# Will this change to a Trainium2 kernel pass its check?

The kernel runs 3 model parts in a row (fnetb, mingru, cerebras) on the 8 cores of one Trainium2 chip. It is written with Tile and Bass and kept as a source tree under src/, which a build step joins into one file. The check builds it, runs it in the instruction-level simulator with the race detector on, and compares the outputs with a reference. The source before the change passes.

## The change

~~~diff
--- a/src/cerebras/softmax.py
+++ b/src/cerebras/softmax.py
@@ -8,7 +8,7 @@
         env.put(weights=[env.arena.take("cerebras.weights", i) for i in range(2)], new_weights={}, inverse={})
     weights = env.get("weights")[head]
     peak, fresh, total = small("peak"), small("fresh"), small("total")
-    nc.vector.reduce_max(peak[:], scores[:], axis=env.axis_x)
+    env.marks.set("scores", nc.vector.reduce_max(peak[:], scores[:], axis=env.axis_x))
     nc.vector.tensor_scalar(peak[:], peak[:], new[:], -1.0, ALU.max, ALU.mult)
     fourfold = scores[:].rearrange("p (i j) -> p j i", j=4).unsqueeze(2).broadcast_to([P, 4, 4, 32])
     nc.scalar.activation(weights[:], fourfold, ACT.Exp, bias=peak[:], accum_out=total[:])
--- a/src/common/consts.py
+++ b/src/common/consts.py
@@ -74,8 +74,9 @@
         nc, arena = self.env.nc, self.env.arena
         short = arena.take("const.place_short", parts=1)
         nc.vector.tensor_copy(short[:], self.place_row[:])
-        ps = arena.bank("place", 0, [9])
-        nc.tensor.matmul(ps[:], self.ones[:], short[:], start=True, stop=True)
-        self.place = arena.take("const.place")
-        nc.vector.tensor_copy(self.place[:], ps[:])
+        self.place_sums = arena.bank("place", 0, [9])
+        nc.tensor.matmul(self.place_sums[:], self.ones[:], short[:], start=True, stop=True)
+    def keep_place(self):
+        self.place = self.env.arena.take("const.place")
+        self.env.nc.vector.tensor_copy(self.place[:], self.place_sums[:])
 
--- a/src/common/outputs.py
+++ b/src/common/outputs.py
@@ -1,16 +1,19 @@
 from concourse import mybir
 from src.common.env import BF16, CORES, P
 from src.common.exchange import cores
+from src.common.ordering import wait_for
 def make_box(env, index):
     box = env.nc.dram_tensor(f"box_{index}", [P, CORES, env.outs[index].shape[1]], BF16)
     env.put(**{f"box_{index}": box})
     return box[:, :, :]
-def store_tokens(env, index, y):
+def store_tokens(env, index, y, mark=None):
     nc, box = env.nc, env.get(f"box_{index}")
     rows = env.outs[index].rearrange("(r p) d -> p r d", p=P)
     for _, rank in cores(env.tc, mybir.EngineType.SP):
         if rank == 0:
-            nc.sync.dma_start(out=rows[:, 0, :], in_=y)
+            first = nc.sync.dma_start(out=rows[:, 0, :], in_=y)
+            if mark:
+                wait_for(env, first.ins, env.marks[mark], "the queues are kept free until then")
             nc.sync.dma_start(out=rows[:, 1:, :], in_=box[:, 1:, :])
 def store_columns(env, index, y, box):
     nc = env.nc
--- a/src/schedule.py
+++ b/src/schedule.py
@@ -69,12 +69,13 @@
     ("m.load", mingru_loads.load_up_and_down),
     ("c.load", values_in(5, 9)),
     ("f.norm_b", norm_b),
+    ("m.place", lambda env: env.consts.keep_place()),
     ("warm", warm(8, 1)),
     ("m.norm_a", mingru_norm_a),
     ("m.scans", scans_and_ends),
     ("m.side", side_branch),
     ("m.weigh", weigh_scans),
-    ("c.keys", keys_turned(2, "aaaaaa")),
+    ("c.keys", keys_turned(2, "aaaaaaaa")),
     ("c.bias", cerebras_loads.pick_biases),
     ("warm", warm(10, 1)),
     ("m.start", start_states),
@@ -84,7 +85,8 @@
     ("m.finish", finish_scans),
     ("m.out", out_proj),
     ("hold", hold("m.theirs")),
-    ("m.norm_m", lambda env: mingru_norm_m(env, keys_turned(8, "aaaa"))),
+    ("c.keys", keys_turned(10, "aa")),
+    ("m.norm_m", lambda env: mingru_norm_m(env, keys_turned(12, "aaaa"))),
     ("c.load", keys_in(8, 12)),
     ("c.load", values_in(0, 5)),
     ("c.load", values_in(9, 11)),
@@ -92,16 +94,14 @@
     ("c.clear", clear_spread),
     ("m.down", mingru_down),
     ("c.clear", cerebras_norms.clear_slots),
-    ("c.keys", keys_turned(12, "aaaaaa")),
+    ("c.keys", keys_turned(16, "aaaaa")),
     ("c.hand_over", hand_over),
-    ("c.keys", keys_turned(18, "dadada")),
+    ("c.keys", keys_turned(21, "dad")),
     ("warm", warm(24)),
     ("c.norm_a", cerebras_norms.norm_a),
     ("hold", hold("x")),
     ("c.load", values_in(11, 12)),
     ("c.load", cerebras_loads.load_out),
-    ("f.store", lambda env: store_tokens(env, 0, env.get("y0")[:])),
-    ("m.store", lambda env: store_tokens(env, 1, env.get("y1")[:])),
     ("c.load", cerebras_loads.load_up),
     ("c.query", query_and_key),
     ("c.query", spread_query),
@@ -110,6 +110,8 @@
     ("c.scores", lambda env: scores(env, 0)),
     ("c.scores", lambda env: scores(env, 1)),
     ("c.softmax", lambda env: softmax(env, 0)),
+    ("f.store", lambda env: store_tokens(env, 0, env.get("y0")[:], "scores")),
+    ("m.store", lambda env: store_tokens(env, 1, env.get("y1")[:])),
     ("c.value", value),
     ("c.softmax", lambda env: softmax(env, 1)),
     ("c.weights", lambda env: spread_weights(env, 0)),
~~~

## Review

The diff splits the place computation in src/common/consts.py, so the bank named place is now read later, by keep_place, after f.norm_b. Which lines of src/ name the place bank, the place tiles, the bank and take methods, and who else claims bank slots under that pool?

~~~text
$ grep -rnE 'place|\.bank\(|def bank|def take|keep_place' src
src/schedule.py:65:    ("m.place", lambda env: env.consts.spread_place()),
src/common/halves.py:11:            ps = env.arena.bank("other", c)
src/common/halves.py:24:        ps = env.arena.bank("own", c)[:, :CHUNK]
src/common/arena.py:17:    "columns": (7, 2, 3), "rows": (0, 1), "heads": (6,), "place": (7,),
src/common/arena.py:36:        return f"{name.replace('.', '_')}_{self.serial}"
src/common/arena.py:37:    def take(self, name, copy=0, parts=P):
src/common/arena.py:43:    def take_all(self, name):
src/common/arena.py:45:    def bank(self, purpose, turn=0, shape=(512,), dtype=F32, parts=P):
src/common/tables.py:5:    ps = env.arena.bank("warm", turn, [192])
src/common/consts.py:11:    "place_row": ("const", 1024, [9], F32),
src/common/consts.py:17:    "place_short": ("const", 7552, [9], BF16),
src/common/consts.py:18:    "place": ("const", 7584, [9], F32),
src/common/consts.py:26:def place_table():
src/common/consts.py:45:        self.load_place()
src/common/consts.py:63:    def load_place(self):
src/common/consts.py:65:        table = env.nc.inline_tensor(place_table(), name="places")
src/common/consts.py:68:        self.place_row = env.arena.take("const.place_row", parts=1)
src/common/consts.py:69:        sem = env.tc.alloc_semaphore("place")
src/common/consts.py:70:        with env.tc.tile_critical(done={(sem, 32): [self.place_row[:], self.x_own[:]]}):
src/common/consts.py:72:            env.nc.scalar.dma_start(out=self.place_row[:], in_=table[bass.ds(number, 1), :]).then_inc(sem, 16)
src/common/consts.py:73:    def spread_place(self):
src/common/consts.py:75:        short = arena.take("const.place_short", parts=1)
src/common/consts.py:76:        nc.vector.tensor_copy(short[:], self.place_row[:])
src/common/consts.py:77:        ps = arena.bank("place", 0, [9])
src/common/consts.py:79:        self.place = arena.take("const.place")
src/common/consts.py:80:        nc.vector.tensor_copy(self.place[:], ps[:])
src/common/vectors.py:41:    sums = env.arena.bank("columns", part, [count(COLUMNS[first:last])])
src/common/vectors.py:56:    turned = env.arena.bank("heads", 0, [2, 3], dtype=BF16)
src/common/vectors.py:64:        ps = env.arena.bank(purpose, turn, [step])
src/common/turns.py:5:    turned = env.arena.bank(purpose, turn, [len(blocks), rows], BF16)
src/common/turns.py:12:    turned = [env.arena.bank("turn", i, [(blocks + 1) // 2, P], BF16) for i in range(2)]
src/common/pipeline.py:13:    return [env.arena.bank(purpose, i, shape) for i in range(len(BANKS[purpose]))]
src/fnetb/transform.py:15:    sums = [env.arena.bank("mix", j, [2, 256]) for j in range(3)]
src/fnetb/transform.py:27:    outs = [env.arena.bank("width", c) for c in range(2)]
src/mingru/chain.py:18:    nc, take, place = env.nc, env.arena.take, env.consts.place
src/mingru/chain.py:28:    nc.vector.tensor_scalar(ends[:, 1, :], either[:, 0, :], place[:, EVEN : EVEN + 1], None, ALU.mult)
src/mingru/chain.py:29:    nc.vector.scalar_tensor_tensor(ends[:, 1, :], either[:, 1, :], place[:, ODD : ODD + 1], ends[:, 1, :], ALU.mult, ALU.add)
src/mingru/chain.py:33:    nc, small, place = env.nc, env.arena.small, env.consts.place
src/mingru/chain.py:36:    before, after = (place[:, i : i + 3].unsqueeze(2).broadcast_to([P, 3, N]) for i in (BEFORE, NOT_BEFORE))
src/mingru/chain.py:48:    first = place[:, EVEN : EVEN + 2].unsqueeze(2).broadcast_to([P, 2, N])
(58 lines in all)
~~~

The grep showed that src/common/arena.py:17 puts place in bank 7, in the same tuple list as columns, and line 45 defines bank. What else do the bank table and bank, take and small methods say about bank 7 and tags?

~~~text
$ cat -n src/common/arena.py | sed -n '1,75p'
1	from math import prod
2	from concourse import bass
3	from src.common.env import BF16, F32, P
4	ZONES = {
5	    "const": (0, 8192),
6	    "key": (8192, 49152),
7	    "val": (57344, 49152),
8	    "wa": (106496, 36864),
9	    "wb": (143360, 36864),
10	    "act": (180224, 30720),
11	    "zero": (210944, 384),
12	}
13	SIZE = {BF16: 2, F32: 4}
14	BANK_BYTES = 2048
15	BANKS = {
16	    "time": (0, 1), "mix": (2, 3, 4), "width": (5, 6),
17	    "columns": (7, 2, 3), "rows": (0, 1), "heads": (6,), "place": (7,),
18	    "turn": (0, 1), "keys": (6, 7, 0, 1),
19	    "up": (0, 1, 2, 3), "gate": (0, 1), "update": (2, 3),
20	    "other": (2, 3), "own": (4, 5),
21	    "query": (0, 1), "key": (4, 5), "new": (6, 7), "scores": (2, 3), "value": (0, 1), "weights": (4, 5),
22	    "attended": (0, 1), "mixed": (6, 7), "out": (0,), "down": (4, 5, 6), "sum": (0,), "bias": (7,), "warm": (7, 1),
23	}
24	class Arena:
25	    def __init__(self, tc, stack, plans):
26	        self.sbuf = stack.enter_context(tc.tile_pool(name="arena", bufs=1))
27	        self.psum = stack.enter_context(tc.tile_pool(name="banks", bufs=1, space=bass.MemoryType.PSUM))
28	        self.small_pool = stack.enter_context(tc.tile_pool(name="small", bufs=2))
29	        self.plan = {f"{layer}.{name}": spec for layer, plan in plans.items() for name, spec in plan.items()}
30	        for name, (zone, at, shape, dtype, *copies) in self.plan.items():
31	            need = prod(shape) * SIZE[dtype] * (copies[0] if copies else 1)
32	            assert at % 32 == 0 and at + need <= ZONES[zone][1], f"{name} does not fit in zone {zone}: {at} + {need}"
33	        self.serial = 0
34	    def label(self, name):
35	        self.serial += 1
36	        return f"{name.replace('.', '_')}_{self.serial}"
37	    def take(self, name, copy=0, parts=P):
38	        zone, at, shape, dtype, *copies = self.plan[name]
39	        assert copy < (copies[0] if copies else 1)
40	        offset = ZONES[zone][0] + at + copy * prod(shape) * SIZE[dtype]
41	        label = self.label(name)
42	        return self.sbuf.tile([parts, *shape], dtype, name=label, tag=label, offset=offset)
43	    def take_all(self, name):
44	        return [self.take(name, i) for i in range(self.plan[name][4])]
45	    def bank(self, purpose, turn=0, shape=(512,), dtype=F32, parts=P):
46	        assert prod(shape) * SIZE[dtype] <= BANK_BYTES
47	        label = self.label(f"ps_{purpose}")
48	        bank = BANKS[purpose][turn % len(BANKS[purpose])]
49	        return self.psum.tile([parts, *shape], dtype, name=label, tag=label, offset=bank * BANK_BYTES)
50	    def small(self, tag, shape, dtype=F32, parts=P):
51	        return self.small_pool.tile([parts, *shape], dtype, name=tag, tag=tag)
~~~

The same grep showed spread_place at src/schedule.py:65, outside the hunks of the diff. What is the full order of steps between the place matmul and the new keep_place, and around the moved stores and key turns?

~~~text
$ cat -n src/schedule.py | sed -n '48,127p'
48	    ("m.load", mingru_loads.load_gates),
49	    ("warm", warm(36)),
50	    ("f.turn", turn_time),
51	    ("f.mix_time", mix_time),
52	    ("f.mix_width", mix_width),
53	    ("c.load", keys_in(0, 2)),
54	    ("m.load", mingru_loads.load_side_and_out),
55	    ("c.load", keys_in(2, 4)),
56	    ("m.load", mingru_loads.load_gate),
57	    ("c.load", keys_in(4, 7)),
58	    ("f.columns", lambda env: spread_columns(env, 0)),
59	    ("f.columns", lambda env: spread_columns(env, 1)),
60	    ("f.norm_a", fnetb_norm_a),
61	    ("table", table(ACT.Gelu_apprx_tanh)),
62	    ("f.up", fnetb_up),
63	    ("f.down", fnetb_down),
64	    ("f.rows", fnetb_loads.spread_rows),
65	    ("m.place", lambda env: env.consts.spread_place()),
66	    ("table", table(ACT.Silu)),
67	    ("c.keys", keys_turned(0, "aa")),
68	    ("f.columns", lambda env: spread_columns(env, 2)),
69	    ("m.load", mingru_loads.load_up_and_down),
70	    ("c.load", values_in(5, 9)),
71	    ("f.norm_b", norm_b),
72	    ("warm", warm(8, 1)),
73	    ("m.norm_a", mingru_norm_a),
74	    ("m.scans", scans_and_ends),
75	    ("m.side", side_branch),
76	    ("m.weigh", weigh_scans),
77	    ("c.keys", keys_turned(2, "aaaaaa")),
78	    ("c.bias", cerebras_loads.pick_biases),
79	    ("warm", warm(10, 1)),
80	    ("m.start", start_states),
81	    ("c.load", keys_in(7, 8)),
82	    ("c.load", cerebras_loads.load_q),
83	    ("c.load", cerebras_loads.load_kv),
84	    ("m.finish", finish_scans),
85	    ("m.out", out_proj),
86	    ("hold", hold("m.theirs")),
87	    ("m.norm_m", lambda env: mingru_norm_m(env, keys_turned(8, "aaaa"))),
88	    ("c.load", keys_in(8, 12)),
89	    ("c.load", values_in(0, 5)),
90	    ("c.load", values_in(9, 11)),
91	    ("m.gate_up", gate_up),
92	    ("c.clear", clear_spread),
93	    ("m.down", mingru_down),
94	    ("c.clear", cerebras_norms.clear_slots),
95	    ("c.keys", keys_turned(12, "aaaaaa")),
96	    ("c.hand_over", hand_over),
97	    ("c.keys", keys_turned(18, "dadada")),
98	    ("warm", warm(24)),
99	    ("c.norm_a", cerebras_norms.norm_a),
100	    ("hold", hold("x")),
101	    ("c.load", values_in(11, 12)),
102	    ("c.load", cerebras_loads.load_out),
103	    ("f.store", lambda env: store_tokens(env, 0, env.get("y0")[:])),
104	    ("m.store", lambda env: store_tokens(env, 1, env.get("y1")[:])),
105	    ("c.load", cerebras_loads.load_up),
106	    ("c.query", query_and_key),
107	    ("c.query", spread_query),
108	    ("c.new", new_scores),
109	    ("table", table(ACT.Exp)),
110	    ("c.scores", lambda env: scores(env, 0)),
111	    ("c.scores", lambda env: scores(env, 1)),
112	    ("c.softmax", lambda env: softmax(env, 0)),
113	    ("c.value", value),
114	    ("c.softmax", lambda env: softmax(env, 1)),
115	    ("c.weights", lambda env: spread_weights(env, 0)),
116	    ("c.weights", lambda env: spread_weights(env, 1)),
117	    ("table", table(ACT.Gelu_apprx_tanh)),
118	    ("c.mix", lambda env: weighted_sum(env, 0)),
119	    ("c.mix", lambda env: weighted_sum(env, 1)),
120	    ("c.mix", mix),
121	    ("c.bias", cerebras_loads.spread_bias_down),
122	    ("warm", warm(28)),
123	    ("c.out", cerebras_out),
124	    ("warm", warm(50)),
125	    ("c.norm_m", cerebras_norms.norm_m),
126	    ("hold", hold("x2")),
127	    ("c.load", cerebras_loads.load_down),
~~~

src/common/arena.py:17-18 puts columns turn 0, place and keys turn 1 all in bank 7, and src/schedule.py:67 runs keys_turned(0, "aa") between the place matmul at line 65 and the new keep_place after line 71. Where are keys_turned, hand_over, marks, wait_for and hold defined, and who uses them?

~~~text
$ grep -rnE 'keys_turned|def (hand_over|hold|wait_for|keys_in|values_in|norm_b|gate_up|mingru_norm_m|softmax|clear_spread)|\bmarks\b|wait_for|store_tokens|keys_left' src
src/schedule.py:14:from src.common.outputs import store_columns, store_tokens
src/schedule.py:31:def keys_in(first, last):
src/schedule.py:33:def keys_turned(first, engines):
src/schedule.py:35:def values_in(first, last):
src/schedule.py:37:def hold(mark):
src/schedule.py:67:    ("c.keys", keys_turned(0, "aa")),
src/schedule.py:77:    ("c.keys", keys_turned(2, "aaaaaa")),
src/schedule.py:87:    ("m.norm_m", lambda env: mingru_norm_m(env, keys_turned(8, "aaaa"))),
src/schedule.py:95:    ("c.keys", keys_turned(12, "aaaaaa")),
src/schedule.py:97:    ("c.keys", keys_turned(18, "dadada")),
src/schedule.py:103:    ("f.store", lambda env: store_tokens(env, 0, env.get("y0")[:])),
src/schedule.py:104:    ("m.store", lambda env: store_tokens(env, 1, env.get("y1")[:])),
src/common/halves.py:21:        env.marks.set(mark, nc.gpsimd.tensor_copy(spot[:], theirs[:, 0:1]))
src/common/outputs.py:8:def store_tokens(env, index, y):
src/common/stream.py:2:from src.common.ordering import wait_for
src/common/stream.py:13:    def hold(self, mark):
src/common/stream.py:14:        self.holder = self.env.marks[mark]
src/common/stream.py:23:            wait_for(self.env, section, self.holder, "the stream is held")
src/common/env.py:14:        self.marks = Marks()
src/common/ordering.py:3:def wait_for(env, later, earlier, why):
src/fnetb/norm_b.py:6:def norm_b(env):
src/fnetb/norm_b.py:10:    env.marks.set("f.sums", add_halves(env, own, theirs, total))
src/mingru/chain.py:38:    env.marks.set("ends", nc.vector.tensor_tensor(a[:], product, before, ALU.mult))
src/mingru/out_proj.py:13:    env.marks.set("m.sums", add_halves(env, own, theirs, x1))
src/mingru/gate_up.py:6:def gate_up(env):
src/cerebras/hand_over.py:3:def hand_over(env):
src/cerebras/scores.py:4:def clear_spread(env):
src/cerebras/softmax.py:3:def softmax(env, head):
src/cerebras/norms.py:17:    env.marks.set("x", centered)
src/cerebras/norms.py:26:    env.marks.set("x2", nc.vector.bn_aggr(moments[:], all_x2[:, :, COLS:].bitcast(F32)))
~~~

The definitions are at src/schedule.py:33 (keys_turned) and 37 (hold), src/common/ordering.py:3 (wait_for) and src/common/env.py:14 (marks); hand_over is at src/cerebras/hand_over.py:3. Which lines of src/schedule.py, src/common/ordering.py and the key cache hold words about turns, marks and priority?

~~~text
$ grep -rnE 'schedule.py|class Marks|class KeyCache|def (set|__getitem__|turn|turn_\w+|load_\w+)\(|turn_key|turn\(|"keys"|key_cache|\.keys\b|add_dep\w*|priority|\.wait_op|add_instruction_dep\w*|class \w*Cache' src
src/schedule.py:6:from src.cerebras.cache import load_keys, load_values, turn_keys
src/schedule.py:34:    return lambda env: turn_keys(env, range(first, first + len(engines)), engines)
src/schedule.py:67:    ("c.keys", keys_turned(0, "aa")),
src/schedule.py:77:    ("c.keys", keys_turned(2, "aaaaaa")),
src/schedule.py:95:    ("c.keys", keys_turned(12, "aaaaaa")),
src/schedule.py:97:    ("c.keys", keys_turned(18, "dadada")),
src/common/arena.py:18:    "turn": (0, 1), "keys": (6, 7, 0, 1),
src/common/stream.py:36:    def __getitem__(self, k):
src/common/tables.py:1:def load_table(env, function):
src/common/consts.py:63:    def load_place(self):
src/common/vectors.py:18:def load_vectors(env, engine):
src/common/vectors.py:55:def turn_heads(env):
src/common/turns.py:3:def turn_blocks(env, purpose, turn, blocks):
src/common/turns.py:9:def turn_out(env, row, outs, gain, bias=None):
src/common/ordering.py:5:class Marks:
src/common/ordering.py:8:    def set(self, name, instruction):
src/common/ordering.py:10:    def __getitem__(self, name):
src/fnetb/loads.py:3:def load_transform(env):
src/fnetb/loads.py:14:def load_up(env):
src/fnetb/loads.py:16:def load_down(env):
src/fnetb/transform.py:5:def turn_time(env):
src/mingru/loads.py:1:def load_named(env, *names):
src/mingru/loads.py:4:def load_gates(env):
src/mingru/loads.py:6:def load_side_and_out(env):
src/mingru/loads.py:8:def load_gate(env):
src/mingru/loads.py:10:def load_up_and_down(env):
src/cerebras/cache.py:14:def load_values(env, chunks):
src/cerebras/cache.py:24:def load_keys(env, chunks):
src/cerebras/cache.py:37:def turn_keys(env, groups, engines):
src/cerebras/cache.py:38:    keys, raw = env.live.setdefault("keys", {}), env.get("raw_keys")
src/cerebras/cache.py:44:        turned = turn_blocks(env, "keys", group, [raw[chunk][:, 8 * half + t, :] for t in range(8)])
src/cerebras/scores.py:15:    keys, spread = env.get("keys", "spread_q")
src/cerebras/loads.py:4:def load_projection(env, name):
src/cerebras/loads.py:10:def load_q(env):
src/cerebras/loads.py:12:def load_kv(env):
src/cerebras/loads.py:15:def load_out(env):
src/cerebras/loads.py:19:def load_up(env):
src/cerebras/loads.py:21:def load_down(env):
~~~

src/schedule.py:34 and src/cerebras/cache.py:37-44 give turn_keys, whose line 44 passes the group number as turn of the keys tuple, so group 1 takes bank 7. What do the loads and turn_keys do with raw, key and value memory, and which engine copies out?

~~~text
$ cat -n src/cerebras/cache.py | sed -n '1,58p'
1	from concourse import bass
2	from src.common.env import ACT, P
3	from src.common.turns import turn_blocks
4	QUADS = 4
5	FULL = 8
6	KEY_CHUNKS = (8, 4)
7	RAW = [("raw_key", 0), ("raw_key", 1), ("raw_key", 2), ("raw_key", 3), ("raw_val", 0), ("raw_val", 1), ("raw_val", 2),
8	       ("raw_key", 0), ("raw_wa", 0), ("raw_wa", 1), ("raw_wa", 2), ("raw_wa", 3)]
9	def one_head(env, source, shared):
10	    parity = env.consts.parity(env.nc.sync)
11	    if shared:
12	        return source[bass.ds(parity * 64, 64), 1:2, :, :].rearrange("n o t e -> (n o) t e")
13	    return source[:, bass.ds(parity * 2, 1), :, :].rearrange("n o t e -> (n o) t e")
14	def load_values(env, chunks):
15	    n = 4 * QUADS
16	    for chunk in chunks:
17	        tile = env.arena.take("cerebras.values", chunk)
18	        env.live.setdefault("values", {})[chunk] = tile
19	        shared = chunk >= FULL
20	        first = n * (chunk - FULL * shared)
21	        head = one_head(env, env.ins["cerebras_v_past"], shared)[first : first + n]
22	        rows = head.rearrange("(g s) (i j) e -> s i g (j e)", s=4, j=4)
23	        env.stream.load(tile, [(tile[s * 32 : (s + 1) * 32].rearrange("p g j e -> p g (j e)"), rows[s]) for s in range(4)])
24	def load_keys(env, chunks):
25	    for chunk in chunks:
26	        name, slot = RAW[chunk]
27	        tile = env.arena.take(f"cerebras.{name}", slot)
28	        env.live.setdefault("raw_keys", {})[chunk] = tile
29	        shared = chunk >= KEY_CHUNKS[0]
30	        head = one_head(env, env.ins["cerebras_k_past"], shared)
31	        if shared:
32	            first = 16 * (chunk - KEY_CHUNKS[0])
33	            pieces = [(tile[h * 64 : (h + 1) * 64], head[:, h * 64 + first : h * 64 + first + 16, :]) for h in range(2)]
34	        else:
35	            pieces = [(tile[:], head[:, 16 * chunk : 16 * (chunk + 1), :])]
36	        env.stream.load(tile, pieces)
37	def turn_keys(env, groups, engines):
38	    keys, raw = env.live.setdefault("keys", {}), env.get("raw_keys")
39	    for group, engine in zip(groups, engines, strict=True):
40	        chunk, half = divmod(group, 2)
41	        head = int(chunk >= KEY_CHUNKS[0])
42	        if head not in keys:
43	            keys[head] = env.arena.take(("cerebras.keys_full", "cerebras.keys_shared")[head])
44	        turned = turn_blocks(env, "keys", group, [raw[chunk][:, 8 * half + t, :] for t in range(8)])
45	        first = 8 * (group - 2 * KEY_CHUNKS[0] * head)
46	        if head:
47	            out = keys[1][:].rearrange("p n (h t) -> p h n t", h=2)[:, :, :, first : first + 8]
48	            source = turned[:].rearrange("p t (h n) -> p h n t", h=2)
49	        else:
50	            out, source = keys[0][:, :, first : first + 8], turned[:].rearrange("p t n -> p n t")
51	        env.nc.vector.tensor_copy(out, source) if engine == "d" else env.nc.scalar.activation(out, source, ACT.Copy)
~~~

The copies at src/cerebras/cache.py:44-51 take the bank by group, so groups 0 and 1 claim banks 6 and 7 and the full 2048 bytes likely overlap the place tile, whose copy now comes later. How does lib/concourse handle tiles of explicit offset that overlap a live tile: release, wait or refusal?

~~~text
$ grep -rnE 'overlap|offset: *(int|Optional)|already released|released tile|use.after.release|Deadlock|deadlock|def release|def tile\(' lib/concourse
(library or docs, not printed)
~~~

The library list reached lib/concourse/tile_scheduler.py, which names a deadlock exception and slot waits, and those lines did not show how tiles at given offsets are released. What do docs say of a tile's release, of an explicit offset and of a slot shared by two tiles?

~~~text
$ grep -rnE 'offset=|explicit offset|release[sd]?\b.*(tile|slot|read|last)|last (use|read|access)|slot wait' docs
(library or docs, not printed)
~~~

The list pointed to docs/trainium-docs/programming-models/02-tile.md:46-66, where overlapping tiles at given offsets still get waits at a first write. For a tile that is still to be read when an overlapping tile is written, does the page state a deadlock, a stale read or a silent permission?

~~~text
$ cat -n docs/trainium-docs/programming-models/02-tile.md | sed -n '44,68p'
(library or docs, not printed)
~~~

The page says, in line 48, of tiles placed with offset=, that the first write of a tile waits for the last use of those written before it on its bytes. The changed softmax sets mark scores in both of its calls, and the moved store of y0 waits for that mark; does src/common/ordering.py permit a second set, and what does wait_for add?

~~~text
$ cat -n src/common/ordering.py | sed -n '1,30p'
1	from concourse import mybir
2	SYNC = mybir.DependencyInfo(mybir.DependencyClass.Sync, mybir.DependencyReason.DATA)
3	def wait_for(env, later, earlier, why):
4	    env.tc.add_manual_dep(later, earlier.name, SYNC, reason=why)
5	class Marks:
6	    def __init__(self):
7	        self.named = {}
8	    def set(self, name, instruction):
9	        self.named[name] = getattr(instruction, "ins", instruction)
10	    def __getitem__(self, name):
11	        return self.named[name]
~~~

Line 9 of src/common/ordering.py permits a second set, and line 4 only adds a manual dependency; the second set follows the store in the new schedule. Does src/ fix instruction order with manual_schedule, on which engines do columns, transposes and norm_b work, and where are y0 and y1 placed?

~~~text
$ grep -rnE 'manual_schedule|TileContext|\by[01]\b|nc\.\w+\.transpose|tensor\.matmul\((sums|ps)|\bsums\b|"f\.sums"|bn_aggr|def (add_halves|turn_blocks|spread_columns)' src
src/main.py:25:        stack.enter_context(tc.manual_schedule())
src/schedule.py:103:    ("f.store", lambda env: store_tokens(env, 0, env.get("y0")[:])),
src/schedule.py:104:    ("m.store", lambda env: store_tokens(env, 1, env.get("y1")[:])),
src/schedule.py:135:    with env.tc.manual_schedule():
src/common/halves.py:30:def add_halves(env, own, theirs, out):
src/common/tables.py:7:        env.nc.tensor.matmul(ps[:], env.consts.zeros[:, :128], env.consts.zeros[:], start=True, stop=True)
src/common/consts.py:78:        nc.tensor.matmul(ps[:], self.ones[:], short[:], start=True, stop=True)
src/common/vectors.py:38:def spread_columns(env, part):
src/common/vectors.py:41:    sums = env.arena.bank("columns", part, [count(COLUMNS[first:last])])
src/common/vectors.py:43:    v.waiting.append((tile, sums))
src/common/vectors.py:48:            env.nc.tensor.matmul(sums[:, at + k : at + k + 1], row[:, begin:][:, every(n, k, 0, size)], env.consts.ones[:, :1],
src/common/vectors.py:53:    tile, sums = env.consts.vectors.waiting.pop(0)
src/common/vectors.py:54:    env.nc.vector.tensor_copy(tile[:], sums[:])
src/common/vectors.py:57:    env.nc.tensor.transpose(turned[:].rearrange("p v h -> p (v h)"), env.consts.vectors.heads[:], env.consts.ident[:6, :6])
src/common/vectors.py:65:        nc.tensor.matmul(ps[:], env.consts.ones[:], env.consts.row(name, first, step), start=True, stop=True)
src/common/turns.py:3:def turn_blocks(env, purpose, turn, blocks):
src/common/turns.py:7:        env.nc.tensor.transpose(turned[:, i, :], block, env.consts.ident[:rows, :rows])
src/common/turns.py:15:        nc.tensor.transpose(source, row[:, every(blocks, m)], env.consts.ident[:])
src/common/pipeline.py:10:        last = env.nc.tensor.matmul(ps, left, right, start=i == 0, stop=i == len(pairs) - 1)
src/common/norms.py:15:    nc.vector.bn_aggr(moments[:], stats[:])
src/fnetb/norm_b.py:10:    env.marks.set("f.sums", add_halves(env, own, theirs, total))
src/fnetb/norm_b.py:15:    env.put(y0=y)
src/fnetb/transform.py:15:    sums = [env.arena.bank("mix", j, [2, 256]) for j in range(3)]
src/fnetb/transform.py:18:            nc.tensor.matmul(sums[m // 2][:, m % 2, :], x[k // 2][:, k % 2, every(BLOCKS, m)], turned[:, k, :],
src/fnetb/transform.py:22:        nc.vector.tensor_copy(mixed[:, 2 * j : 2 * j + 2, :P], sums[j][:, :, :P])
src/fnetb/transform.py:23:        nc.scalar.activation(mixed[:, 2 * j : 2 * j + 2, P:], sums[j][:, :, P:], ACT.Copy, scale=-1.0)
src/mingru/norm_m.py:11:        port.go(port.swap(h[OWN][:]), port.to_box(env.get("y0")[:]))
src/mingru/norm_a.py:9:        rms_columns(env, env.get("y0")[:], normed[:], outs, "mingru_g_a", EPS)
src/mingru/finish.py:9:    env.put(y1=y)
src/mingru/out_proj.py:5:    y0, trail, w_o = env.get("y0", "trail", "mingru_w_o")
src/mingru/out_proj.py:9:        add_to(env, out, env.consts.ident[:], y0[:, cols])
src/mingru/out_proj.py:13:    env.marks.set("m.sums", add_halves(env, own, theirs, x1))
src/cerebras/mix.py:20:    env.live.setdefault("sums", {})[head] = ps
src/cerebras/mix.py:23:    v, new, inverse, sums = env.get("v", "new_weights", "inverse", "sums")
src/cerebras/mix.py:28:            nc.vector.scalar_tensor_tensor(v[:, head, :], v[:, head, :], new[head][:], sums[head][:], ALU.mult, ALU.add)
src/cerebras/hand_over.py:7:        y1 = env.get("y1")
src/cerebras/hand_over.py:8:        port.go(port.from_first(y1[:], lambda: env.nc.gpsimd.tensor_copy(x[:], y1[:])), port.to_box(y1[:]))
src/cerebras/scores.py:31:        nc.tensor.matmul(ps[:], q[:, head, :], k[:, head, :], start=True, stop=True)
src/cerebras/softmax.py:25:        nc.tensor.transpose(turned[:, j, :], weights[:, j].rearrange("p d i -> p (d i)"), env.consts.ident[:])
src/cerebras/norms.py:26:    env.marks.set("x2", nc.vector.bn_aggr(moments[:], all_x2[:, :, COLS:].bitcast(F32)))
~~~

src/main.py:25 and src/schedule.py:135 enter manual_schedule; columns are summed by nc.tensor (vectors.py:48) and copied by nc.vector (54); the lines did not show where y0 and y1 lie. Does norm_b, which precedes keep_place, need work that stands behind key group 1 on nc.tensor or nc.scalar?

~~~text
$ cat -n src/fnetb/norm_b.py | sed -n '1,24p'
1	from src.common.env import ALU
2	from src.common.halves import add_halves
3	from src.common.norms import mean_and_rstd
4	from src.common.vectors import keep_columns
5	from src.fnetb.config import CHUNK, EPS
6	def norm_b(env):
7	    nc = env.nc
8	    (own, theirs), gain, bias = env.get("fnetb_sums", "fnetb_gain", "fnetb_bias")
9	    total, y = env.arena.take("fnetb.sum"), env.arena.take("fnetb.y")
10	    env.marks.set("f.sums", add_halves(env, own, theirs, total))
11	    moments, rstd = mean_and_rstd(env, [total[:, c * CHUNK : (c + 1) * CHUNK] for c in range(2)], EPS)
12	    nc.vector.scalar_tensor_tensor(total[:], total[:], moments[:, 0:1], gain[:], ALU.subtract, ALU.mult)
13	    nc.vector.scalar_tensor_tensor(y[:], total[:], rstd[:], bias[:], ALU.mult, ALU.add)
14	    keep_columns(env)
15	    env.put(y0=y)
~~~

src/fnetb/norm_b.py:14 calls keep_columns as its last nc.vector work, and src/common/vectors.py:53-54 copies a waiting PSUM tile there, so norm_b likely needs nc.tensor work behind key group 1. Does the check end in a cycle of waits over bank 7, as the traced lines suggest?

## Verdict

1. The change moves the copy of the place sums from src/schedule.py:65 to a step after norm_b (line 71), and moves both stores behind softmax 0.
2. Before, consts.py:77-80 wrote and read bank 7 in one step, ahead of line 67.
3. Bank 7: arena.py:17-18 gives it to place and to keys turn 1. cache.py:44 passes the group as turn, so group 1 of keys_turned(0, "aa") claims it while place is unread. The Tile page says that a first write waits for the earlier tile's last use, now keep_place.
4. Engine order: main.py:25 and schedule.py:135 use manual_schedule. On nc.tensor the transposes of group 1 (turns.py:7) stand ahead of the matmuls of spread_columns 2 (vectors.py:48). On nc.vector the copy by keep_columns (norm_b.py:14, vectors.py:54) stands ahead of keep_place. Group 1 waits for keep_place, keep_place stands behind keep_columns, keep_columns waits for the matmuls, and they stand behind group 1. That is a cycle. That norm_b pops part 2 is likely; the pops of parts 0 and 1 were not read.
5. Marks: ordering.py:9 permits a second set, and the store comes between both sets, so it takes head 0's mark.
6. Key groups: the new ranges still run from 0 to 23; each chunk's load stands earlier in schedule.py.
7. Open: the bytes of y0 and y1 until the later stores, and the queue behind the held store. The cycle in step 4 weighs most.

Forecast: deadlock.

## The check

~~~text
tile_stack_fnetb_mingru_cerebras.py: 50 modules, 1559 lines
E   concourse.bass_interp.DeadlockException: Deadlock detected!
E   Tile mingru_w_up_89_1234 (needed by I-5245, InstRemoteWaitInc from src/common/stream.py:18) is waiting for a slot of tag 'mingru_w_up_89' (without tag= or offset=, a tile's tag is its name) of pool 'arena' (bufs=1); live tiles on the bytes of that tag's free slots: const_column_rows_2_10_132.
E   Tile ps_keys_86_1166 (needed by I-1167, InstMatmult from src/common/turns.py:7) is waiting for a slot of tag 'ps_keys_86' (without tag= or offset=, a tile's tag is its name) of pool 'banks' (bufs=1); live tiles on the bytes of that tag's free slots: ps_place_83_1149.
E   If tiles on the same bytes must be live at the same time, give one of them other bytes, for example with offset= or a larger ring window.
Core 0 deadlocked waiting for tile slot mingru_w_up_89_1234 (space=SB, bytes=786432, tag=Some("mingru_w_up_89_arena_95")) in I-5245
Core 0 deadlocked waiting for tile slot ps_keys_86_1166 (space=PSUM, bytes=262144, tag=Some("ps_keys_86_banks_98")) in I-1167
(cores stuck: [0]; every core's waits and its program are in check.log)
1 failed
~~~

## Finding the cause

The check names ps_keys_86 waiting for ps_place_83 and a held column_rows_2 tile, so the cycle over bank 7 is the cause and keep_place is the late use. Another bank for place needs its earlier users to be done: what do src/common/vectors.py:38-70 read and keep from the columns and rows banks?

~~~text
$ cat -n src/common/vectors.py | sed -n '36,72p'
36	            engine.dma_start(out=out, in_=in_).then_inc(sem, 16)
37	    return SimpleNamespace(where=where, heads=heads, waiting=[])
38	def spread_columns(env, part):
39	    v = env.consts.vectors
40	    first, last = CUTS[part : part + 2]
41	    sums = env.arena.bank("columns", part, [count(COLUMNS[first:last])])
42	    tile = env.arena.take(f"const.columns_{part}")
43	    v.waiting.append((tile, sums))
44	    at = 0
45	    for name, n in COLUMNS[first:last]:
46	        row, begin, size = v.where[name]
47	        for k in range(n):
48	            env.nc.tensor.matmul(sums[:, at + k : at + k + 1], row[:, begin:][:, every(n, k, 0, size)], env.consts.ones[:, :1],
49	                                 start=True, stop=True)
50	        v.where[name] = (tile, at, n)
51	        at += n
52	def keep_columns(env):
53	    tile, sums = env.consts.vectors.waiting.pop(0)
54	    env.nc.vector.tensor_copy(tile[:], sums[:])
55	def turn_heads(env):
56	    turned = env.arena.bank("heads", 0, [2, 3], dtype=BF16)
57	    env.nc.tensor.transpose(turned[:].rearrange("p v h -> p (v h)"), env.consts.vectors.heads[:], env.consts.ident[:6, :6])
58	    return turned
59	def spread_row(env, name, out, purpose, turn=0):
60	    nc = env.nc
61	    n = out.shape[1]
62	    step = 384 if n % 384 == 0 else n
63	    for first in range(0, n, step):
64	        ps = env.arena.bank(purpose, turn, [step])
65	        nc.tensor.matmul(ps[:], env.consts.ones[:], env.consts.row(name, first, step), start=True, stop=True)
66	        nc.scalar.activation(out[:, first : first + step], ps[:], ACT.Copy)
~~~

src/common/vectors.py:64-66 shows that spread_row copies its bank out on nc.scalar in the same step, and line 54 copies columns only at keep_columns. Which callers use spread_row, keep_columns, warm, pipeline banks, turns and the halves, and with which purpose and turn?

~~~text
$ grep -rnE 'spread_row\(|keep_columns\(|turn_out\(|turn_blocks\(|warm_up|def warm|banks_of|make_halves|halves import|pipeline import|banks\(|turn_heads|arena\.bank' src
src/main.py:8:from src.common.pipeline import Counters
src/schedule.py:15:from src.common.tables import load_table, warm_up
src/schedule.py:41:def warm(products, turn=0):
src/schedule.py:42:    return lambda env: warm_up(env, products, turn)
src/common/halves.py:11:            ps = env.arena.bank("other", c)
src/common/halves.py:24:        ps = env.arena.bank("own", c)[:, :CHUNK]
src/common/tables.py:4:def warm_up(env, products, turn=0):
src/common/tables.py:5:    ps = env.arena.bank("warm", turn, [192])
src/common/consts.py:77:        self.place_sums = arena.bank("place", 0, [9])
src/common/vectors.py:41:    sums = env.arena.bank("columns", part, [count(COLUMNS[first:last])])
src/common/vectors.py:52:def keep_columns(env):
src/common/vectors.py:55:def turn_heads(env):
src/common/vectors.py:56:    turned = env.arena.bank("heads", 0, [2, 3], dtype=BF16)
src/common/vectors.py:59:def spread_row(env, name, out, purpose, turn=0):
src/common/vectors.py:64:        ps = env.arena.bank(purpose, turn, [step])
src/common/turns.py:3:def turn_blocks(env, purpose, turn, blocks):
src/common/turns.py:5:    turned = env.arena.bank(purpose, turn, [len(blocks), rows], BF16)
src/common/turns.py:9:def turn_out(env, row, outs, gain, bias=None):
src/common/turns.py:12:    turned = [env.arena.bank("turn", i, [(blocks + 1) // 2, P], BF16) for i in range(2)]
src/common/pipeline.py:13:    return [env.arena.bank(purpose, i, shape) for i in range(len(BANKS[purpose]))]
src/common/norms.py:35:    turn_out(env, normed, out, gain)
src/fnetb/down.py:1:from src.common.halves import OWN, half_sums
src/fnetb/norm_a.py:2:from src.common.halves import OTHER, OWN
src/fnetb/norm_a.py:13:            keep_columns(env)
src/fnetb/norm_a.py:15:        turn_out(env, normed[:], outs, "fnetb_g_a0", "fnetb_b_a0")
src/fnetb/up.py:2:from src.common.halves import OTHER, OWN
src/fnetb/up.py:3:from src.common.pipeline import activated, uses
src/fnetb/loads.py:20:    spread_row(env, "fnetb_g_b0", gain, "rows", 0)
src/fnetb/loads.py:21:    spread_row(env, "fnetb_b_b0", bias, "rows", 1)
src/fnetb/norm_b.py:2:from src.common.halves import add_halves
src/fnetb/norm_b.py:14:    keep_columns(env)
src/fnetb/transform.py:9:        ps = turn_blocks(env, "time", i, [time[:, i, every(TIME_BLOCKS, k)] for k in range(TIME_BLOCKS)])
src/fnetb/transform.py:15:    sums = [env.arena.bank("mix", j, [2, 256]) for j in range(3)]
src/fnetb/transform.py:27:    outs = [env.arena.bank("width", c) for c in range(2)]
src/mingru/norm_m.py:2:from src.common.halves import OTHER, OWN
src/mingru/down.py:1:from src.common.halves import half_sums
src/mingru/chain.py:3:from src.common.halves import OTHER, OWN
src/mingru/norm_a.py:2:from src.common.halves import OTHER, OWN
src/mingru/recurrence.py:2:from src.common.halves import OTHER, OWN
src/mingru/recurrence.py:8:    ps = env.arena.bank(purpose, c, [slots.stop - slots.start, P])
(63 lines in all)
~~~

norm_b.py:10 calls add_halves on own and theirs, and own takes banks 4 and 5 (halves.py:24, arena.py:20), so these banks could be live until norm_b. What do src/common/halves.py:1-40 do with the banks other and own, and when is each bank read for the last time?

~~~text
$ cat -n src/common/halves.py | sed -n '1,40p'
1	from src.common.env import ACT, ALU, P
2	CHUNK = 384
3	WIDTH = 2 * CHUNK
4	OWN, OTHER = 0, 1
5	def half_sums(env, mine, theirs, part, rest=None, mark=None):
6	    nc = env.nc
7	    mine, theirs = env.arena.take(mine), env.arena.take(theirs)
8	    cols = [slice(c * CHUNK, (c + 1) * CHUNK) for c in range(2)]
9	    with env.exchange.open(theirs[:]) as port:
10	        for c in range(2):
11	            ps = env.arena.bank("other", c)
12	            part(ps[:, :CHUNK], OTHER, cols[c])
13	            if c:
14	                nc.scalar.activation(mine[:, cols[c]], ps[:, :CHUNK], ACT.Copy)
15	            else:
16	                nc.vector.tensor_copy(mine[:, cols[c]], ps[:, :CHUNK])
17	        port.go(port.swap(mine[:]))
18	        port.receive(16)
19	    if mark:
20	        spot = env.arena.small("spot", [1])
21	        env.marks.set(mark, nc.gpsimd.tensor_copy(spot[:], theirs[:, 0:1]))
22	    own = []
23	    for c in range(2):
24	        ps = env.arena.bank("own", c)[:, :CHUNK]
25	        part(ps, OWN, cols[c])
26	        if rest:
27	            rest(ps, cols[c])
28	        own.append(ps)
29	    return own, theirs
30	def add_halves(env, own, theirs, out):
31	    added = []
32	    for c, ps in enumerate(own):
33	        cols = slice(c * CHUNK, (c + 1) * CHUNK)
34	        added.append(env.nc.vector.tensor_tensor(out[:, cols], ps, theirs[:, cols], ALU.add))
35	    return added[0]
~~~

halves.py:11-16 copies bank 2 out before its swap, while banks 4 and 5 stay live until line 34 and bank 3 holds columns part 2, so bank 2 is likely free for place. What const bytes do place_row, place_short and place share with others, now that place is taken later?

~~~text
$ cat -n src/common/consts.py | sed -n '1,80p'
1	import numpy as np
2	from concourse import bass
3	from concourse.masks import make_identity
4	from src.common.env import BF16, CORES, F32, P
5	from src.common.vectors import COLUMNS, CUTS, EARLY_ROWS, ROWS, count, load_vectors
6	BEFORE, NOT_BEFORE, ODD, EVEN = 0, 3, 6, 7
7	PLAN = {
8	    "ident": ("const", 0, [P], BF16),
9	    "ident32": ("const", 256, [P], F32),
10	    "ones": ("const", 768, [P], BF16),
11	    "place_row": ("const", 1024, [9], F32),
12	    "columns_0": ("const", 1088, [count(COLUMNS[: CUTS[1]])], F32),
13	    "columns_1": ("const", 1184, [count(COLUMNS[CUTS[1] : CUTS[2]])], F32),
14	    "columns_2": ("const", 1280, [count(COLUMNS[CUTS[2] :])], F32),
15	    "rows": ("const", 1536, [sum(n for _, n in ROWS)], BF16),
16	    "minus_half": ("const", 7520, [1], F32),
17	    "place_short": ("const", 7552, [9], BF16),
18	    "place": ("const", 7584, [9], F32),
19	    "column_rows_0": ("act", 6144, [P * count(COLUMNS[: CUTS[1]])], BF16),
20	    "column_rows_1": ("act", 18432, [P * count(COLUMNS[CUTS[1] : CUTS[2]])], BF16),
21	    "column_rows_2": ("wb", 16384, [P * count(COLUMNS[CUTS[2] :])], BF16),
22	    "heads": ("act", 29440, [P], BF16),
23	    "zeros": ("zero", 0, [192], BF16),
24	    "early_rows": ("wb", 30208, [sum(n for _, n in EARLY_ROWS)], BF16),
25	}
26	def place_table():
27	    rows = []
28	    for c in range(CORES):
29	        before = [float(q < c // 2) for q in range(3)]
30	        rows.append([*before, *(1.0 - b for b in before), float(c % 2), float(1 - c % 2), float(c % 2)])
31	    return np.array(rows, np.float32)
32	class Consts:
33	    def __init__(self, env):
34	        nc, arena = env.nc, env.arena
35	        self.env = env
36	        self.numbers = {engine: engine.partition_id() for engine in (nc.sync, nc.scalar, nc.vector)}
37	        self.ident32 = arena.take("const.ident32")
38	        make_identity(nc, self.ident32[:])
39	        self.ident = arena.take("const.ident")
40	        nc.vector.tensor_copy(self.ident[:], self.ident32[:])
41	        self.ones = arena.take("const.ones", parts=1)
42	        nc.vector.memset(self.ones[:], 1.0)
43	        self.minus_half = arena.take("const.minus_half")
44	        nc.vector.memset(self.minus_half[:], -0.5)
45	        self.load_place()
46	        self.vectors = load_vectors(env, nc.scalar)
47	        self.zeros = arena.take("const.zeros")
48	        nc.gpsimd.memset(self.zeros[:], 0.0)
49	    def column(self, name, block=0, n=1):
50	        columns, first, size = self.vectors.where[name]
51	        assert block + n <= size
52	        return columns[:, first + block : first + block + n]
53	    def tile_of(self, name):
54	        return self.vectors.where[name][0]
55	    def row(self, name, first=0, n=None):
56	        rows, start, size = self.vectors.where[name]
57	        n = size - first if n is None else n
58	        return rows[:, start + first : start + first + n]
59	    def number(self, engine):
60	        return self.numbers[engine]
61	    def parity(self, engine):
62	        return self.number(engine) % 2
63	    def load_place(self):
64	        env = self.env
65	        table = env.nc.inline_tensor(place_table(), name="places")
66	        number = self.number(env.nc.scalar)
67	        self.x_own = env.arena.take("fnetb.x_own")
68	        self.place_row = env.arena.take("const.place_row", parts=1)
69	        sem = env.tc.alloc_semaphore("place")
70	        with env.tc.tile_critical(done={(sem, 32): [self.place_row[:], self.x_own[:]]}):
71	            env.nc.scalar.dma_start(out=self.x_own[:], in_=env.ins["fnetb_x"][bass.ds(number * P, P), :]).then_inc(sem, 16)
72	            env.nc.scalar.dma_start(out=self.place_row[:], in_=table[bass.ds(number, 1), :]).then_inc(sem, 16)
73	    def spread_place(self):
74	        nc, arena = self.env.nc, self.env.arena
75	        short = arena.take("const.place_short", parts=1)
76	        nc.vector.tensor_copy(short[:], self.place_row[:])
77	        self.place_sums = arena.bank("place", 0, [9])
78	        nc.tensor.matmul(self.place_sums[:], self.ones[:], short[:], start=True, stop=True)
79	    def keep_place(self):
80	        self.place = self.env.arena.take("const.place")
~~~

The notes on y0 and y1 stayed open because the earlier lines did not show their bytes, and the stores now come after softmax 0. Which plan entries lie in the act zone, and at what offsets and sizes do they lie beside the y tiles?

~~~text
$ grep -rnE '"act", [0-9]+' src
src/common/consts.py:19:    "column_rows_0": ("act", 6144, [P * count(COLUMNS[: CUTS[1]])], BF16),
src/common/consts.py:20:    "column_rows_1": ("act", 18432, [P * count(COLUMNS[CUTS[1] : CUTS[2]])], BF16),
src/common/consts.py:22:    "heads": ("act", 29440, [P], BF16),
src/fnetb/plan.py:12:    "normed": ("act", 0, [WIDTH], BF16),
src/fnetb/plan.py:13:    "x1": ("act", 3072, [WIDTH], BF16, 2),
src/fnetb/plan.py:14:    "hidden": ("act", 6144, [HIDDEN_BLOCKS, 128], BF16, 2),
src/fnetb/plan.py:15:    "mine": ("act", 12288, [WIDTH], BF16),
src/fnetb/plan.py:16:    "theirs": ("act", 15360, [WIDTH], BF16),
src/fnetb/plan.py:17:    "sum": ("act", 18432, [WIDTH], F32),
src/fnetb/plan.py:18:    "gain": ("act", 24576, [WIDTH], BF16),
src/fnetb/plan.py:19:    "bias": ("act", 26112, [WIDTH], BF16),
src/fnetb/plan.py:20:    "y": ("act", 27648, [WIDTH], BF16),
src/mingru/plan.py:22:    "normed": ("act", 0, [WIDTH], BF16),
src/mingru/plan.py:23:    "h": ("act", 3072, [2, WIDTH], BF16),
src/mingru/plan.py:24:    "mine": ("act", 12288, [WIDTH], BF16),
src/mingru/plan.py:25:    "theirs": ("act", 15360, [WIDTH], BF16),
src/mingru/plan.py:26:    "sum": ("act", 18432, [WIDTH], F32),
src/mingru/plan.py:27:    "normed_m": ("act", 1536, [WIDTH], BF16),
src/mingru/plan.py:28:    "h_m": ("act", 24576, [WIDTH], BF16, 2),
src/mingru/plan.py:29:    "hidden": ("act", 6144, [HIDDEN_BLOCKS, 128], BF16, 2),
src/mingru/plan.py:30:    "mine_m": ("act", 13824, [WIDTH], BF16),
src/mingru/plan.py:31:    "theirs_m": ("act", 16896, [WIDTH], BF16),
src/mingru/plan.py:32:    "y": ("act", 29184, [WIDTH], BF16),
src/cerebras/plan.py:22:    "x": ("act", 0, [HALF_WIDTH], BF16),
src/cerebras/plan.py:23:    "normed": ("act", 21504, [WIDTH], BF16),
src/cerebras/plan.py:24:    "q": ("act", 3072, [2, 128], BF16),
src/cerebras/plan.py:25:    "k": ("act", 3584, [2, 128], BF16),
src/cerebras/plan.py:26:    "v": ("act", 4096, [2, 128], F32),
src/cerebras/plan.py:27:    "scratch": ("act", 5120, [128], F32),
src/cerebras/plan.py:28:    "h": ("act", 6144, [2, BLOCKS, 128], BF16),
src/cerebras/plan.py:29:    "weights": ("act", 12288, [4, 4, 32], BF16, 2),
src/cerebras/plan.py:30:    "mix": ("act", 14336, [2, 128], BF16),
src/cerebras/plan.py:31:    "mix_turned": ("act", 14848, [COLS], BF16),
src/cerebras/plan.py:32:    "all_mix": ("act", 15360, [8, COLS], BF16),
src/cerebras/plan.py:33:    "x2": ("act", 18432, [COLS], F32),
src/cerebras/plan.py:34:    "x2_short": ("act", 19200, [COLS + STATS], BF16),
src/cerebras/plan.py:35:    "all_x2": ("act", 19616, [8, COLS + STATS], BF16),
src/cerebras/plan.py:36:    "normed_m": ("act", 22912, [WIDTH], BF16),
src/cerebras/plan.py:37:    "h_m": ("act", 6144, [BLOCKS, 128], BF16),
src/cerebras/plan.py:38:    "hidden": ("act", 9216, [HIDDEN_BLOCKS, 128], BF16),
(44 lines in all)
~~~

src/common/consts.py:11-18 shows place, place_short and place_row on separate const bytes, and y0 spans 27648 to 29184 and y1 29184 to 30720 in the act zone, where no printed cerebras offset begins. Four lines of that list were cut. Does the build order all tiles once place lies in bank 2?

The message names ps_keys_86, needed by the transposes at src/common/turns.py:7, waiting for the bytes of ps_place_83. src/common/arena.py:17-18 puts place and keys turn 1 in bank 7. The new step m.place, after norm_b in src/schedule.py, sets it off: keep_place is then the last read of the place sums and stands on nc.vector behind keep_columns (src/fnetb/norm_b.py:14). That copy needs the matmuls of spread_columns 2 (vectors.py:48), which stand on nc.tensor behind key group 1. The group waits for keep_place, so no side moves. The held column_rows_2 tile, on whose bytes mingru_w_up waits, likely follows, since its matmuls have not run.

~~~diff
--- a/src/common/arena.py
+++ b/src/common/arena.py
@@ -14,7 +14,7 @@
 BANK_BYTES = 2048
 BANKS = {
     "time": (0, 1), "mix": (2, 3, 4), "width": (5, 6),
-    "columns": (7, 2, 3), "rows": (0, 1), "heads": (6,), "place": (7,),
+    "columns": (7, 2, 3), "rows": (0, 1), "heads": (6,), "place": (2,),
     "turn": (0, 1), "keys": (6, 7, 0, 1),
     "up": (0, 1, 2, 3), "gate": (0, 1), "update": (2, 3),
     "other": (2, 3), "own": (4, 5),
~~~

The check likely passes. Bank 2 was last used by the first half of other, copied out at src/common/halves.py:16 in f.down, and key groups 0 and 1, columns part 2 and the own halves take banks 6, 7, 3, 4 and 5, so keep_place likely blocks none of them.

~~~text
tile_stack_fnetb_mingru_cerebras.py: 50 modules, 1559 lines
Relative error of output 0 in the simulator: 3.581e-03
Relative error of output 1 in the simulator: 6.006e-03
Relative error of output 2 in the simulator: 7.166e-03
1 passed
~~~

## Why

The build stopped with a deadlock in Tile's scheduler: ps_keys_86, needed at src/common/turns.py:7, waited for bytes held by ps_place_83. The change had moved the copy of the place sums into keep_place, after norm_b, while src/common/arena.py gave place and keys turn 1 bank 7. On nc.vector, keep_place stood behind the copy of keep_columns; the matmuls of spread_columns 2, which that copy likely needs, stood behind key group 1 on nc.tensor. Moving place alone to bank 2 made the check pass, with keep_place still after norm_b. That isolates the shared bank; the route through keep_columns comes from the source, and no run tested it separately.

In these runs, place in bank 7 held with its copy ahead of key group 1 and failed with the copy after norm_b, where place in bank 2 held.

Read before the verdict: src/common/arena.py:1-75, src/schedule.py:48-127, src/cerebras/cache.py:1-58, docs/trainium-docs/programming-models/02-tile.md:44-68, src/common/ordering.py:1-30, src/fnetb/norm_b.py:1-24.
